# Will this change to a Trainium2 kernel pass its check?

The kernel runs 3 model parts in a row (ditl, santa, persimmon) on the 8 cores of one Trainium2 chip. It is written with Tile and Bass and kept as a source tree under src/, which a build step joins into one file. The check builds it, runs it in the instruction-level simulator with the race detector on, and compares the outputs with a reference. The source before the change passes.

## The change

~~~diff
--- a/src/ditl/layer.py
+++ b/src/ditl/layer.py
@@ -69,6 +69,7 @@
     load_next(env)
     ffn.up(env, m)
     weights.down(env, range(2, 8))
+    santa_weights.up(env, (0, 1, 2))
     ffn.down(env, m)
 def finish(env, cc, slot):
     m = env.ditl
--- a/src/persimmon/keys.py
+++ b/src/persimmon/keys.py
@@ -1,24 +1,17 @@
-from src.common.groups import Groups
-from src.common.section import section
 from src.common.types import BF16
-def unit(env, s, groups, n):
+def units(env, s, groups, ns):
     nc, c = env.nc, env.consts
-    pair = env.stream.get(f"c_k{n // 4}")[:, 2 * (n % 4) : 2 * (n % 4) + 2, :]
-    def matmuls(bank):
-        for i in range(8):
-            last = nc.tensor.transpose(bank.bitcast(BF16)[:, i * 128 : (i + 1) * 128], pair[:, i // 4, (i % 4) * 128 : (i % 4 + 1) * 128], c.ident[:])
-        return last
-    eng, up, copy = ((nc.vector, s.dve, nc.vector.tensor_copy), (nc.scalar, s.act, nc.scalar.copy))[n % 2 and n < 11]
-    groups.run(matmuls, (eng, up, lambda bank: [copy(pair.rearrange("p g f -> p (g f)"), bank.bitcast(BF16))]))
-def free(env, s, ns, banks):
-    kr = [env.stream.get(f"c_k{n // 4}") for n in ns]
-    s.free(s.pe, env.consts.ident, *kr)
-    for up in (s.dve, s.act):
-        s.free(up, *kr, *env.arena.banks(*banks))
-def turn(env, m, ns, which, banks):
-    with section(env, "c_keys", which) as s:
-        groups = Groups(env, s, banks)
-        for n in ns:
-            unit(env, s, groups, n)
-        free(env, s, ns[::4], banks)
+    for n in ns:
+        kr = env.stream.get(f"c_k{n // 4}")
+        pair = kr[:, 2 * (n % 4) : 2 * (n % 4) + 2, :]
+        def matmuls(bank):
+            for i in range(8):
+                last = nc.tensor.transpose(bank.bitcast(BF16)[:, i * 128 : (i + 1) * 128], pair[:, i // 4, (i % 4) * 128 : (i % 4 + 1) * 128], c.ident[:])
+            return last
+        eng, up, copy = ((nc.vector, s.dve, nc.vector.tensor_copy), (nc.scalar, s.act, nc.scalar.copy))[n % 2 and n < 11]
+        bank = env.arena.psum[groups.banks[groups.at % len(groups.banks)]]
+        groups.run(matmuls, (eng, up, lambda bank: [copy(pair.rearrange("p g f -> p (g f)"), bank.bitcast(BF16))]))
+        s.free(up, kr, bank)
+        s.free(s.pe, kr)
+    s.free(s.pe, c.ident)
 
--- a/src/persimmon/layer.py
+++ b/src/persimmon/layer.py
@@ -8,15 +8,12 @@
 def coefficients(env):
     prepare.coefficients(env, env.persimmon)
     consts.ready_pool(env)
-def turn_keys(env, ns, which, banks=(6, 7, 4, 5)):
-    keys.turn(env, env.persimmon, ns, which, banks)
-def turn_first_keys(env):
-    groups = []
-    def step(s, n):
-        groups or groups.append(Groups(env, s, (4, 5)))
-        keys.unit(env, s, groups[0], n)
-        if n == 3:
-            keys.free(env, s, [n], (4, 5))
+def turn_keys(env):
+    units, groups = iter(range(12)), {}
+    def step(s, n, banks):
+        if s not in groups:
+            groups[s] = Groups(env, s, banks)
+        keys.units(env, s, groups[s], [next(units) for _ in range(n)])
     return step
 def load_projection(env, i):
     weights.projection(env, i)
--- a/src/persimmon/weights.py
+++ b/src/persimmon/weights.py
@@ -1,14 +1,14 @@
 def keys(env, js):
     w = env.ins["persimmon_k_past"].rearrange("b h s d -> (b h s d)").rearrange("(g p f) -> p g f", p=128, f=512)
     for j in js:
-        env.stream.load(f"c_k{j}", [128, 8, 512], lambda t, j=j: [(t[:], w[:, 8 * j : 8 * j + 8, :])], slot=12 + j)
+        env.stream.load(f"c_k{j}", [128, 8, 512], lambda t, j=j: [(t[:], w[:, 8 * j : 8 * j + 8, :])], slot=(6, 12, 7)[j])
 def values(env, js):
     w = env.ins["persimmon_v_past"].rearrange("b h s d -> (b h s d)").rearrange("(g p f) -> p g f", p=128, f=512)
     for j in js:
-        env.stream.load(f"c_v{j}", [128, 8, 512], lambda t, j=j: [(t[:], w[:, 8 * j : 8 * j + 8, :])], slot=(8, 0, 1)[j])
+        env.stream.load(f"c_v{j}", [128, 8, 512], lambda t, j=j: [(t[:], w[:, 8 * j : 8 * j + 8, :])], slot=(8, 4, 5)[j])
 def projection(env, i):
     n = "qkv"[i]
     env.stream.load(f"c_w{n}", [128, 16, 256], lambda t: [(t[:], env.ins[f"persimmon_w_{n}"].rearrange("(p k) c -> p k c", k=16))], slot=9 + i)
 def out(env):
-    env.stream.load("c_o", [128, 16, 256], lambda t: [(t[:], env.ins["persimmon_w_o"].rearrange("(k p) c -> p k c", p=128))], slot=10)
+    env.stream.load("c_o", [128, 16, 256], lambda t: [(t[:], env.ins["persimmon_w_o"].rearrange("(k p) c -> p k c", p=128))], slot=13)
 
--- a/src/santa/layer.py
+++ b/src/santa/layer.py
@@ -14,7 +14,6 @@
     env.pack_b.turn(nc, env.arena.bank(3), env.consts.ident)
     fold.bias(env, m)
     weights.out(env)
-    persimmon_weights.keys(env, (1, 2))
 def give(cc, slot, m, g, t):
     exchange.scatter(cc, slot, getattr(m, f"zo{g}{t}")[:], getattr(m, f"po{g}{t}")[:], "R (S i) f -> S (R i) f", i=16)
 def attention_half(env):
@@ -34,14 +33,15 @@
         out.load(env, m)
         persimmon.load(env)
         env.stream.behind(m.xt1)
-        weights.up(env, range(4))
-        persimmon.turn_keys(env, range(4, 12), 0)
+        weights.up(env, (3,))
+        warm.up(env, 20, 3)
         qkv.first(env, m)
         products = out.Products(env, m)
         attention.early(env, m, products)
         for t in range(3):
             give(cc, 3 + t, m, 0, t)
         qkv.later(env, m)
+        warm.up(env, 6, 3, 2)
         sums(env, 0, 0, (6, 7))
         attention.late(env, m, products, second(env, 0))
         share(env, cc, 9, 0)
@@ -79,25 +79,24 @@
         share(env, cc, 0, 1)
         stream.sent(m.h21a, m.h21b)
         persimmon.coefficients(env)
-        persimmon_weights.keys(env, (0,))
+        persimmon_weights.keys(env, range(3))
+        for i in range(3):
+            persimmon.load_projection(env, i)
         ffn.up(env, m, 0, 3, b_up)
         stream.pause()
+        persimmon.load_values(env, (0,))
         ditl.finish(env, cc, 2)
+        keys = persimmon.turn_keys(env)
         for part in range(4):
-            ffn.up(env, m, 1, part, b_up)
+            ffn.up(env, m, 1, part, b_up, (lambda s: keys(s, 2, (6, 7))) if part else None)
             stream.pause()
-            if part < 3:
-                persimmon.load_projection(env, part)
-            else:
-                persimmon.load_values(env, (0,))
-            if part in (1, 2):
-                out.add_bias(env, m, part - 1, 6, 2)
-        down(env, cc, 3, 1, 2, 0, persimmon.turn_first_keys(env))
+            (lambda: persimmon.load_values(env, (1,)), lambda: persimmon.load_values(env, (2,)), lambda: persimmon.load_output(env), lambda: None)[part]()
+            if part in (0, 1):
+                out.add_bias(env, m, part, 2, 2)
+        down(env, cc, 3, 1, 2, 0, lambda s, n: keys(s, 1, (4, 5)))
         ditl.store(env, 0, 1)
-        persimmon.load_values(env, (1,))
-        down(env, cc, 4, 1, 0, 1, lambda s, n: ffn.add_up(env, m, s, 1, 2, 4, per.work) if n == 2 else None)
+        down(env, cc, 4, 1, 0, 1, lambda s, n: (lambda: keys(s, 1, (2, 3)), lambda: keys(s, 1, (2, 3)), lambda: ffn.add_up(env, m, s, 1, 2, 4, per.work), lambda: None)[n]())
         ditl.store(env, 2, 3)
-        persimmon.load_values(env, (2,))
         down(env, cc, 5, 1, 1, 0, persimmon.norm(env), [lambda: persimmon.share(env, cc, 6)])
         ditl.store(env, 4, 5, 6, 7)
         ffn.sums(env, m, 1, 0, 2, 4)
@@ -127,7 +126,6 @@
         persimmon.rotate(env)
         exchange.switch(env, persimmon.share_rows(env, cc, 0), *(to_core_0(env, cc, 1 + t, 1, t) for t in (2, 0, 1)))
         store(env, 5, 3, 4)
-        persimmon.load_output(env)
         down(env, cc, 5, 0, 1, 0, persimmon.score(env))
         persimmon.base(env)
         persimmon.maxima(env)
--- a/src/santa/plan.py
+++ b/src/santa/plan.py
@@ -1,7 +1,7 @@
 from src.common.types import BF16, F32, KB
 A = 4 * KB
 T = A + 196 * KB
-SLOTS = [A + (100 + 8 * i) * KB for i in range(12)]
+SLOTS = [A + (100 + 8 * i if i < 12 else 8 * i - 20) * KB for i in range(15)]
 ROWS = lambda at: ([128, 2048], BF16, at)
 TABLE = {
     "wf": ([128, 8, 512], BF16, A + 44 * KB),
@@ -33,7 +33,7 @@
     "mix1": ([128, 2, 384], BF16, A + 2 * KB),
     "pairs32": ([128, 128], F32, A + 27 * KB),
     "pairs16": ([128, 128], BF16, A + 27 * KB + 512),
-    "po00": ROWS(SLOTS[5]), "po01": ROWS(SLOTS[5] + 4 * KB), "po02": ROWS(SLOTS[6]),
+    "po00": ROWS(SLOTS[12]), "po01": ROWS(SLOTS[12] + 4 * KB), "po02": ROWS(SLOTS[6]),
     "po10": ROWS(SLOTS[6] + 4 * KB), "po11": ROWS(SLOTS[9]), "po12": ROWS(SLOTS[9] + 4 * KB),
     "zo00": ROWS(SLOTS[10]), "zo01": ROWS(SLOTS[10] + 4 * KB), "zo02": ROWS(SLOTS[11]),
     "zo10": ROWS(SLOTS[11] + 4 * KB), "zo11": ROWS(SLOTS[8]), "zo12": ROWS(SLOTS[8] + 4 * KB),
@@ -52,6 +52,6 @@
     **{f"part0{t}": ROWS(A + (52 + 4 * t) * KB) for t in range(3)},
     **{f"z{t}": ROWS(A + (64 + 4 * t) * KB) for t in range(3)},
     **{f"y1{t}": ([128, 1024], BF16, A + (10, 24, 0)[t] * KB) for t in range(3)},
-    **{f"y0{t}": ([128, 1024], BF16, SLOTS[3] + 2 * t * KB) for t in range(3)},
+    **{f"y0{t}": ([128, 1024], BF16, SLOTS[14] + 2 * t * KB) for t in range(3)},
 }
 
--- a/src/santa/weights.py
+++ b/src/santa/weights.py
@@ -7,8 +7,8 @@
     env.stream.load("b_o", [128, 2, 2048], lambda t: [(t[:], tiled(env.ins["santa_w_o"], 0, 2))], slot=7)
 def up(env, js):
     for j in js:
-        env.stream.load(f"b_up{j}", [128, 16, 256], lambda t, j=j: [(t[:], tiled(env.ins["santa_w_up"], 0, 16, (256 * j, 256 * j + 256)))], slot=j)
+        env.stream.load(f"b_up{j}", [128, 16, 256], lambda t, j=j: [(t[:], tiled(env.ins["santa_w_up"], 0, 16, (256 * j, 256 * j + 256)))], slot=(4, 5, 13, 14)[j])
 def down(env, js):
     for j in js:
-        env.stream.load(f"b_down{j}", [128, 2, 2048], lambda t, j=j: [(t[:], tiled(env.ins["santa_w_down"], 2 * j, 2))], slot=4 + j)
+        env.stream.load(f"b_down{j}", [128, 2, 2048], lambda t, j=j: [(t[:], tiled(env.ins["santa_w_down"], 2 * j, 2))], slot=j)
 
~~~

## Review

This first listing is to show which files src/ holds, so that the placement, stream and section code behind the moved slots and the interleaved key turns can be found.

~~~text
$ wc -l src/*
     1 src/NAME
   206 src/build.py
    28 src/common/arena.py
     6 src/common/bias.py
    15 src/common/columns.py
    58 src/common/consts.py
    10 src/common/env.py
    50 src/common/exchange.py
    18 src/common/groups.py
    53 src/common/norm.py
    26 src/common/section.py
    40 src/common/stream.py
     5 src/common/tokens.py
    15 src/common/types.py
    17 src/common/warm.py
     5 src/common/weights.py
    85 src/ditl/attention.py
     6 src/ditl/config.py
    54 src/ditl/ffn.py
    81 src/ditl/layer.py
    37 src/ditl/ln.py
    64 src/ditl/mod.py
    35 src/ditl/out.py
    72 src/ditl/pipeline.py
    48 src/ditl/plan.py
    94 src/ditl/qkv.py
    17 src/ditl/weights.py
    24 src/main.py
     5 src/persimmon/config.py
    23 src/persimmon/keys.py
    73 src/persimmon/layer.py
    25 src/persimmon/ln.py
    15 src/persimmon/out.py
    43 src/persimmon/plan.py
    25 src/persimmon/prepare.py
    23 src/persimmon/proj.py
    49 src/persimmon/rotate.py
    18 src/persimmon/scores.py
    28 src/persimmon/softmax.py
    57 src/persimmon/values.py
    13 src/persimmon/weights.py
   114 src/santa/attention.py
     5 src/santa/config.py
    89 src/santa/ffn.py
    39 src/santa/fold.py
   148 src/santa/layer.py
    58 src/santa/ln.py
    67 src/santa/out.py
    56 src/santa/plan.py
    58 src/santa/qkv.py
    13 src/santa/weights.py
     9 src/schedule.py
  2223 total
~~~

The listing shows src/common/stream.py with 40 lines, the likely home of the slot loads. This read is to show how a load into a slot waits for earlier owners of those bytes and which queue carries it.

~~~text
$ cat -n src/common/stream.py | sed -n '1,40p'
1	from src.common.types import BF16, KB
2	SLOT = 8 * KB
3	SLOTS = 12
4	RING = 104 * KB
5	CACHE = 80 * KB
6	class Stream:
7	    def __init__(self, env):
8	        self.env, self.loads = env, {}
9	        self.sems = [env.tc.alloc_semaphore(f"slot{i}") for i in range(SLOTS + 3)]
10	        self.gate, self.held = env.tc.alloc_semaphore("gate"), 0
11	        self.paused = env.tc.alloc_semaphore("paused")
12	    def behind(self, *sources):
13	        sp = self.env.nc.sync
14	        with self.env.tc.tile_critical(name="behind", done={(self.paused, 1): [t[:] for t in sources]}):
15	            sp.clobber_nop([sp.lower_ap(t[:]) for t in sources])
16	            sp.nop().then_inc(self.paused, 1)
17	    def sent(self, *sources):
18	        self.held += 1
19	        self.behind(*sources)
20	    def pause(self):
21	        self.held += 1
22	        with self.env.tc.tile_critical(name="pause", done={(self.paused, 1): []}):
23	            self.env.nc.sync.wait_ge(self.gate, self.held)
24	            self.env.nc.sync.nop().then_inc(self.paused, 1)
25	    def close(self):
26	        self.behind(*{t.name: t for t in self.loads.values()}.values())
27	    def go(self, engine):
28	        engine.nop().then_inc(self.gate, 1)
29	    def load(self, name, shape, srcs, slot):
30	        at = RING + slot * SLOT if slot < SLOTS else CACHE + (slot - SLOTS) * SLOT
31	        t = self.env.arena.place(f"w_{name}", shape, BF16, at)
32	        parts, done, sem = srcs(t), {}, self.sems[slot]
33	        with self.env.tc.tile_critical(name=f"load_{name}", done=done):
34	            for view, src in parts:
35	                self.env.nc.sync.dma_start(out=view, in_=src).then_inc(sem, 16)
36	            done[(sem, 16 * len(parts))] = [t[:]]
37	        self.loads[name] = t
38	        return t
39	    def get(self, name):
40	        return self.loads[name]
~~~

The listing shows src/common/section.py with 26 lines. This read is to show what a section is, and how s.free records a release and which semaphores it uses.

~~~text
$ cat -n src/common/section.py | sed -n '1,26p'
1	from contextlib import contextmanager
2	ENGINES = ("pe", "act", "dve", "pool", "sp")
3	class Count:
4	    def __init__(self, sem):
5	        self.sem, self.n = sem, 0
6	    def up(self, inst, by=1):
7	        inst.then_inc(self.sem, by)
8	        self.n += by
9	        return self.n
10	class Section:
11	    def __init__(self, sems, done):
12	        self.done = done
13	        for name, sem in zip(ENGINES, sems):
14	            setattr(self, name, Count(sem))
15	    def free(self, count, *tensors, at=None):
16	        self.done.setdefault((count.sem, count.n if at is None else at), []).extend(t[:] for t in tensors)
17	@contextmanager
18	def section(env, name, which=0):
19	    done = {}
20	    s = Section(env.sems[which], done)
21	    with env.tc.tile_critical(name=name, done=done):
22	        yield s
23	        for e in ENGINES:
24	            c = getattr(s, e)
25	            if c.n:
26	                done.setdefault((c.sem, c.n), [])
~~~

The listing shows src/common/groups.py with 18 lines, whose banks and at fields the changed key code reads. This read is to show whether those fields exist and how a bank is reused.

~~~text
$ cat -n src/common/groups.py | sed -n '1,18p'
1	class Groups:
2	    def __init__(self, env, s, banks):
3	        self.env, self.s, self.banks, self.at = env, s, banks, 0
4	        self.freed = {b: None for b in banks}
5	    def run(self, matmuls, *outs):
6	        b = self.banks[self.at % len(self.banks)]
7	        self.at += 1
8	        for count, n in self.freed[b] or ():
9	            self.env.nc.tensor.wait_ge(count.sem, n)
10	        bank = self.env.arena.bank(b)
11	        n = self.s.pe.up(matmuls(bank))
12	        self.freed[b] = []
13	        for engine, count, f in outs:
14	            engine.wait_ge(self.s.pe.sem, n)
15	            for inst in f(bank):
16	                count.up(inst)
17	            self.freed[b].append((count, count.n))
18	        return bank
~~~

The listing shows src/santa/layer.py with 148 lines. This read of the first part is to show the order of loads, sections and sends in the attention half.

~~~text
$ cat -n src/santa/layer.py | sed -n '1,75p'
1	from src.common import exchange, warm
2	from src.common.section import section
3	from src.common.types import ALL
4	from src.ditl import layer as ditl
5	from src.persimmon import layer as persimmon
6	from src.persimmon import weights as persimmon_weights
7	from src.santa import attention, ffn, fold, ln, out, plan, qkv, weights
8	def load(env):
9	    env.santa = env.arena.table("b", plan.TABLE)
10	    env.pack_b = fold.load(env, env.santa)
11	    out.build(env, env.santa)
12	def early(env):
13	    nc, m = env.nc, env.santa
14	    env.pack_b.turn(nc, env.arena.bank(3), env.consts.ident)
15	    fold.bias(env, m)
16	    weights.out(env)
17	    persimmon_weights.keys(env, (1, 2))
18	def give(cc, slot, m, g, t):
19	    exchange.scatter(cc, slot, getattr(m, f"zo{g}{t}")[:], getattr(m, f"po{g}{t}")[:], "R (S i) f -> S (R i) f", i=16)
20	def attention_half(env):
21	    tc, m, x = env.tc, env.santa, env.ditl.y
22	    landing = [m.xs0[:], m.xs1[:], m.kvs[:], m.h2s0a[:], m.h2s0b[:]] + [getattr(m, f"zo{g}{t}")[:] for g in range(2) for t in range(3)]
23	    with tc.collective(replica_groups=ALL, shared_outs=landing, sems=11) as cc:
24	        warm.up(env, 2, 7)
25	        ln.first(env, m, x)
26	        exchange.gather(cc, 0, m.xs0[:], m.xt0[:], "R p k i -> S p R k i")
27	        env.pack_b.out(env.nc, m.cols[:], "b_q", "b_m")
28	        fold.bias_out(env, m)
29	        qkv.keys_values(env, m)
30	        exchange.settle(env, m.xt0)
31	        exchange.gather(cc, 1, m.kvs[:], m.kv[:], "R p k t -> S p R k t")
32	        exchange.settle(env, m.kv)
33	        exchange.gather(cc, 2, m.xs1[:], m.xt1[:], "R p k i -> S p R k i")
34	        out.load(env, m)
35	        persimmon.load(env)
36	        env.stream.behind(m.xt1)
37	        weights.up(env, range(4))
38	        persimmon.turn_keys(env, range(4, 12), 0)
39	        qkv.first(env, m)
40	        products = out.Products(env, m)
41	        attention.early(env, m, products)
42	        for t in range(3):
43	            give(cc, 3 + t, m, 0, t)
44	        qkv.later(env, m)
45	        sums(env, 0, 0, (6, 7))
46	        attention.late(env, m, products, second(env, 0))
47	        share(env, cc, 9, 0)
48	        for t in range(3):
49	            give(cc, 6 + t, m, 1, t)
50	        env.stream.sent(m.po10, m.po11, m.po12)
51	        weights.down(env, range(4))
52	def sums(env, g, which, banks):
53	    with section(env, f"b_x1{g}", which) as s:
54	        for pair in range(2):
55	            out.add(env, env.santa, s, g, pair, env.ditl.y, banks[pair])
56	def second(env, g):
57	    c, at = env.consts, env.pack_b.at
58	    return ln.Second(env, env.santa, g, (c.power3, c.power4)[g], [at[n][0] for n in ("g_m", "b_m")])
59	def share(env, cc, slot, g):
60	    m = env.santa
61	    for i, part in enumerate("ab"):
62	        src = getattr(m, f"h2{g}{part}")
63	        exchange.gather(cc, slot + i, getattr(m, f"h2s{g}{part}")[:], src[:], "R p k i -> S p R k i")
64	        if i == 0:
65	            exchange.settle(env, src)
66	def up_half(env):
67	    tc, m, c, stream, per = env.tc, env.santa, env.consts, env.stream, env.persimmon
68	    b_up, one = env.pack_b.at["b_up"][0], second(env, 1)
69	    ffn.up_first(env, m, b_up)
70	    sums(env, 1, 2, (1, 3))
71	    landing = [t[:] for t in ffn.tokens(m, 1)] + [env.y0_all[:, :, :], m.z0[:], m.z1[:], m.z2[:], per.hs[:]]
72	    def level(s):
73	        one.spread(s)
74	        one.level(s)
75	    ffn.up(env, m, 0, 2, b_up, level)
~~~

This read of the second part of src/santa/layer.py is to show the order of loads, sections and sends in the feed-forward half, where the key turns move to.

~~~text
$ cat -n src/santa/layer.py | sed -n '76,148p'
76	    with tc.collective(replica_groups=ALL, shared_outs=landing, sems=7) as cc:
77	        with section(env, "b_ln2", 1) as s:
78	            one.turn(s)
79	        share(env, cc, 0, 1)
80	        stream.sent(m.h21a, m.h21b)
81	        persimmon.coefficients(env)
82	        persimmon_weights.keys(env, (0,))
83	        ffn.up(env, m, 0, 3, b_up)
84	        stream.pause()
85	        ditl.finish(env, cc, 2)
86	        for part in range(4):
87	            ffn.up(env, m, 1, part, b_up)
88	            stream.pause()
89	            if part < 3:
90	                persimmon.load_projection(env, part)
91	            else:
92	                persimmon.load_values(env, (0,))
93	            if part in (1, 2):
94	                out.add_bias(env, m, part - 1, 6, 2)
95	        down(env, cc, 3, 1, 2, 0, persimmon.turn_first_keys(env))
96	        ditl.store(env, 0, 1)
97	        persimmon.load_values(env, (1,))
98	        down(env, cc, 4, 1, 0, 1, lambda s, n: ffn.add_up(env, m, s, 1, 2, 4, per.work) if n == 2 else None)
99	        ditl.store(env, 2, 3)
100	        persimmon.load_values(env, (2,))
101	        down(env, cc, 5, 1, 1, 0, persimmon.norm(env), [lambda: persimmon.share(env, cc, 6)])
102	        ditl.store(env, 4, 5, 6, 7)
103	        ffn.sums(env, m, 1, 0, 2, 4)
104	        ffn.sums(env, m, 1, 1, 2, 2)
105	def down(env, cc, slot, g, t, which, between=None, ahead=()):
106	    m = env.santa
107	    part = ffn.down(env, m, g, t, which, between)
108	    for f in ahead:
109	        f()
110	    exchange.scatter(cc, slot, getattr(m, f"z{t}")[:], part[:], "R (S i) f -> S (R i) f", i=16)
111	    env.stream.sent(part)
112	def to_core_0(env, cc, slot, g, t):
113	    y, rows = getattr(env.santa, f"y{g}{t}"), (slice(16 * t + 64 * h, 16 * t + 64 * h + 16) for h in range(2))
114	    whole = env.y1[3 * g + t]
115	    return exchange.to_core_0(cc, slot, [([whole[h, r] for r in range(8)], y[at, :]) for h, at in enumerate(rows)], [whole[:, :, :, :]])
116	def store(env, *tiles):
117	    for tile in tiles:
118	        with exchange.on_core_0(env):
119	            rows = env.outs[1][128 * tile : 128 * tile + 128, :]
120	            for h in range(2):
121	                env.nc.sync.dma_start(out=rows[:, 1024 * h : 1024 * h + 1024].rearrange("(r i) f -> r i f", i=16), in_=env.y1[tile][h])
122	def down_half(env):
123	    tc, m, c, stream = env.tc, env.santa, env.persimmon, env.stream
124	    landing = [c.xr[:], c.mixes[:], c.ys[:], m.z0[:], m.z1[:], m.z2[:]] + [y[:, :, :, :] for y in env.y1]
125	    with tc.collective(replica_groups=ALL, shared_outs=landing, sems=12) as cc:
126	        down(env, cc, 4, 0, 0, 1, persimmon.project(env))
127	        persimmon.rotate(env)
128	        exchange.switch(env, persimmon.share_rows(env, cc, 0), *(to_core_0(env, cc, 1 + t, 1, t) for t in (2, 0, 1)))
129	        store(env, 5, 3, 4)
130	        persimmon.load_output(env)
131	        down(env, cc, 5, 0, 1, 0, persimmon.score(env))
132	        persimmon.base(env)
133	        persimmon.maxima(env)
134	        ffn.sums(env, m, 0, 0, 2, 4)
135	        exchange.switch(env, to_core_0(env, cc, 6, 0, 0))
136	        down(env, cc, 7, 0, 2, 1, persimmon.weigh(env))
137	        persimmon.weigh_rest(env)
138	        persimmon.mix(env, cc, 8)
139	        store(env, 0)
140	        ffn.sums(env, m, 0, 1, 2, 4)
141	        ffn.sums(env, m, 0, 2, 1, 4, go=True)
142	        last = persimmon.output(env, cc, 11)
143	        exchange.switch(env, to_core_0(env, cc, 9, 0, 1), to_core_0(env, cc, 10, 0, 2), last)
144	        stream.pause()
145	        store(env, 1)
146	        stream.close()
147	        store(env, 2)
148	        persimmon.finish(env)
~~~

The stream lines show that slots 12 to 14 start at CACHE and every load stands in a tile_critical section whose done names its tile; in the diff of plan.py SLOTS matches after the change (A plus 76, 84, 92 KB). Groups shows a bank waits for counts of its earlier readers within one Groups object. This read is to show where ffn.up and ffn.down call the passed functions, and on which banks and engines.

~~~text
$ cat -n src/santa/ffn.py | sed -n '1,80p'
1	from src.common.groups import Groups
2	from src.common.section import section
3	from src.common.types import ACT, ADD
4	from src.santa import config as cfg
5	FIRST, SECOND = [*range(0, 5), *range(8, 13)], [*range(5, 8), *range(13, 16)]
6	def moving(m, g, k):
7	    a, b = tokens(m, g)
8	    return a[:, :, FIRST.index(k), :] if k in FIRST else b[:, :, SECOND.index(k), :]
9	def tokens(m, g):
10	    return ((m.h2s0a, m.h2s0b), (m.h2s1a, m.h2s1b))[g]
11	def weights(env, n, k):
12	    return env.stream.get(f"b_up{n // 2}")[:, k, n % 2 * 128 : n % 2 * 128 + 128]
13	def up_first(env, m, bias):
14	    nc, a = env.nc, env.arena
15	    with section(env, "b_up0", 0) as s:
16	        for ks in (FIRST, SECOND):
17	            for n in range(4):
18	                for k in ks:
19	                    last = nc.tensor.matmul(a.bank(4 + n)[:, 0:384], weights(env, n, k), moving(m, 0, k), start=k == FIRST[0], stop=k == SECOND[-1])
20	                if ks is SECOND:
21	                    nc.scalar.wait_ge(s.pe.sem, s.pe.up(last))
22	                    s.act.up(gelu(env, m, s, 0, n, a.bank(4 + n), bias))
23	                    s.free(s.act, *a.banks(4 + n))
24	                    if n % 2:
25	                        s.free(s.act, getattr(m, f"hid0{n // 2}"))
26	        env.stream.go(nc.tensor)
27	        s.free(s.pe, *tokens(m, 0), *(env.stream.get(f"b_up{j}") for j in range(2)))
28	        s.free(s.act, m.cols)
29	def gelu(env, m, s, g, n, bank, bias):
30	    out = getattr(m, f"hid{g}{n // 2}")[:, n % 2, :].rearrange("p (t s i) -> p s t i", t=3, s=8)
31	    return env.nc.scalar.activation(out, bank[:, 0:384].rearrange("p (s t i) -> p s t i", s=8, t=3), ACT.Gelu_apprx_tanh, bias=m.cols[:, bias + n : bias + n + 1])
32	def up(env, m, g, part, bias, between=None):
33	    nc, a = env.nc, env.arena
34	    with section(env, f"b_up{g}{part}", part % 2) as s:
35	        groups = Groups(env, s, (4, 5))
36	        for n in (2 * part, 2 * part + 1):
37	            def matmuls(bank):
38	                for k in range(cfg.KT):
39	                    last = nc.tensor.matmul(bank[:, 0:384], weights(env, n, k), moving(m, g, k), start=k == 0, stop=k == cfg.KT - 1)
40	                return last
41	            groups.run(matmuls, (nc.scalar, s.act, lambda bank: [gelu(env, m, s, g, n, bank, bias)]))
42	            s.free(s.act, a.psum[4 + n % 2])
43	            if between and n % 2 == 0:
44	                between(s)
45	        if g == 0 and part == 3:
46	            nc.scalar.preload_act_table(ACT.Exp)
47	        env.stream.go(nc.tensor)
48	        s.free(s.pe, *tokens(m, g), env.stream.get(f"b_up{part}"))
49	        s.free(s.act, getattr(m, f"hid{g}{part}"), m.cols)
50	def down(env, m, g, t, which, between=None):
51	    nc, a, hids, part = env.nc, env.arena, [getattr(m, f"hid{g}{i}") for i in range(4)], getattr(m, f"part{g}{t}")
52	    ws = [env.stream.get(f"b_down{j}") for j in range(4)]
53	    with section(env, f"b_down{g}{t}", which) as s:
54	        groups = Groups(env, s, (6, 7))
55	        for nb in range(4):
56	            cols = slice(nb * 512, (nb + 1) * 512)
57	            def matmuls(bank):
58	                for k in range(cfg.HID):
59	                    last = nc.tensor.matmul(bank, hids[k // 2][:, k % 2, t * 128 : (t + 1) * 128], ws[k // 2][:, k % 2, cols], start=k == 0, stop=k == cfg.HID - 1)
60	                return last
61	            groups.run(matmuls, (nc.scalar, s.act, lambda bank: [nc.scalar.copy(part[:, cols], bank)]))
62	            s.free(s.act, a.psum[6 + nb % 2])
63	            out = s.act.n
64	            if between:
65	                between(s, nb)
66	        env.stream.go(nc.tensor)
67	        s.free(s.pe, *hids, *ws)
68	        s.free(s.act, part, at=out)
69	    return part
70	def add_up(env, m, s, g, t, b, stats=None, go=False):
71	    nc, a, z, y, x1 = env.nc, env.arena, getattr(m, f"z{t}"), getattr(m, f"y{g}{t}"), (m.x10, m.x11)[g]
72	    for pair in range(2):
73	        ps, cols = a.bank(b + pair), slice(512 * pair, 512 * pair + 512)
74	        for h in range(2):
75	            at = 512 * (pair + 2 * h)
76	            last = nc.tensor.matmul(ps[64 * h : 64 * h + 64], env.consts.fold[:, 48 * t : 48 * t + 64], z[:, at : at + 512], start=True, stop=True)
77	        if go and pair:
78	            env.stream.go(nc.tensor)
79	        nc.vector.wait_ge(s.pe.sem, s.pe.up(last))
80	        n = s.dve.up(nc.vector.tensor_tensor(out=y[:, cols], in0=ps, in1=x1[:, cols], op=ADD))
~~~

The change adds a load of three santa weight tiles in src/ditl/layer.py. This read is to show the order of loads around that place and whether the name santa_weights is imported there.

~~~text
$ cat -n src/ditl/layer.py | sed -n '1,80p'
1	from src.common import bias, columns, consts, exchange, tokens, warm
2	from src.common.types import ACT, ALL
3	from src.ditl import attention, ffn, ln, mod, out, plan, qkv, weights
4	from src.santa import weights as santa_weights
5	def start(env):
6	    nc, m = env.nc, env.ditl
7	    nc.scalar.preload_act_table(ACT.Tanh)
8	    mod.load(env, m)
9	    with env.tc.tile_critical(name="a_x", done={(env.loaded, 8 * 16): [m.x[:]]}):
10	        for eng, tiles in ((nc.scalar, (3, 4, 5, 7)), (nc.sync, (0, 1, 2, 6))):
11	            for tile in tiles:
12	                p = tokens.partition(tile)
13	                eng.dma_start(out=m.x[p : p + 16, :], in_=tokens.own_rows(env.ins["ditl_x"], env.pid, tile)).then_inc(env.loaded, 16)
14	    weights.mod(env, 0)
15	    weights.qkv(env)
16	    mod.load_first(env, m)
17	    qkv.load(env, m)
18	    pack = columns.Pack(m.rows)
19	    for name in ("b_mod", "b_up"):
20	        pack.load(nc.sync, name, env.ins["ditl_" + name])
21	    bias.load(nc.sync, m.brow, [env.ins[name][:] for name in ("ditl_b_o", "ditl_b_down")])
22	    mod.load_gates(env, m)
23	    return pack
24	def attention_half(env):
25	    nc, tc = env.nc, env.tc
26	    m = env.ditl = env.arena.table("a", plan.TABLE)
27	    nc.vector.memset(m.v[:], 1.0)
28	    landing = [m.z0[:], m.z1[:], m.xs0[:], m.xs1[:], m.mixes[:]]
29	    with tc.collective(replica_groups=ALL, shared_outs=landing, sems=5) as cc:
30	        pack = start(env)
31	        c = consts.build(env)
32	        mod.silu(env, m)
33	        ln.first(env, m)
34	        exchange.gather(cc, 0, m.z0[:], m.part0[:], "R i f -> S R (i f)")
35	        exchange.gather(cc, 1, m.xs0[:], m.xt0[:], "R p k i -> S p R k i")
36	        exchange.gather(cc, 2, m.xs1[:], m.xt1[:], "R p k i -> S p R k i")
37	        consts.build_rest(env)
38	        qkv.prepare(env, m)
39	        qkv.fold(env, m, 1)
40	        pack.turn(nc, env.arena.bank(7), c.ident)
41	        pack.out(nc, m.bmod[:], "b_mod", "b_up")
42	        consts.build_sums(env)
43	        warm.up(env, 6, 5)
44	        qkv.first(env, m)
45	        attention.early(env, m)
46	        qkv.second(env, m)
47	        env.stream.behind(m.xt0, m.xt1)
48	        weights.mod(env, 1)
49	        weights.out(env)
50	        weights.up(env, range(0, 6))
51	        attention.run(env, m)
52	        exchange.gather(cc, 3, m.z1[:], m.part1[:], "R i f -> S R (i f)")
53	        for g, mix in enumerate((m.mix0, m.mix1)):
54	            exchange.scatter(cc, 4, m.mixes[:, :, g, :], mix[:], "R p (S i) -> S p R i", wait=g == 1, acquire=m.mixes[:])
55	        mod.gate(env, m, 0, 0)
56	        mod.columns(env, m, 1)
57	        warm.up(env, 13, 7, 0)
58	def feed_forward_half(env, load_next):
59	    m = env.ditl
60	    out.run(env, m)
61	    mod.gate(env, m, 1, 0)
62	    warm.up(env, 3, 7, 0)
63	    out.norm_second(env, m)
64	    warm.up(env, 4, 7)
65	    env.stream.behind(m.mix0, m.mix1)
66	    weights.up(env, (6, 7))
67	    weights.down(env, (0, 1))
68	    santa_weights.projections(env)
69	    load_next(env)
70	    ffn.up(env, m)
71	    weights.down(env, range(2, 8))
72	    ffn.down(env, m)
73	def finish(env, cc, slot):
74	    m = env.ditl
75	    exchange.switch(env, exchange.to_core_0(cc, slot, [([env.y0_all[r] for r in range(8)], m.y[:])], [env.y0_all[:, :, :]]))
76	def store(env, *tiles):
77	    for tile in tiles:
78	        p = tokens.partition(tile)
79	        with exchange.on_core_0(env):
80	            rows = env.outs[0][128 * tile : 128 * tile + 128, :].rearrange("(r i) f -> r i f", i=16)
~~~

The new slots lie in the band from CACHE on, used by ditl before. This read of src/ditl/plan.py is to show which ditl tiles lie in A plus 76 KB to A plus 100 KB.

~~~text
$ cat -n src/ditl/plan.py | sed -n '1,48p'
1	from src.common.types import BF16, F32, KB
2	A = 4 * KB
3	TABLE = {
4	    "x": ([128, 1024], BF16, A),
5	    "x1": ([128, 1024], F32, A + 2 * KB),
6	    "xn": ([128, 1024], BF16, A + 6 * KB),
7	    "work": ([128, 64], F32, A + 8 * KB),
8	    "own": ([128, 32], F32, A + 8 * KB + 256),
9	    "cond": ([1, 128], BF16, A + 40 * KB),
10	    "th": ([1, 128], F32, A + 41 * KB),
11	    "srow": ([1, 128], BF16, A + 42 * KB),
12	    "sc": ([128, 1], BF16, A + 8 * KB + 448),
13	    "cols": ([128, 48], F32, A + 8 * KB + 480),
14	    "bmod": ([128, 80], F32, A + 8 * KB + 672),
15	    "rows": ([80, 128], BF16, A + 9 * KB + 32),
16	    "part0": ([16, 128], BF16, A + 9 * KB + 288),
17	    "part1": ([32, 128], BF16, A + 9 * KB + 544),
18	    "y": ([128, 1024], BF16, A + 10 * KB),
19	    "pt": ([128, 2, 8, 512], BF16, A + 12 * KB),
20	    "xs0": ([128, 8, 8, 64], BF16, A + 12 * KB),
21	    "xs1": ([128, 8, 8, 64], BF16, A + 20 * KB),
22	    **{f"hid{i}": ([128, 8, 128], BF16, A + (28 + 2 * i) * KB) for i in range(4)},
23	    "wf": ([128, 3, 8, 128], BF16, A + 28 * KB),
24	    **{f"xt{g}": ([128, 8, 64], BF16, A + (34 + g) * KB) for g in range(2)},
25	    "sh": ([128, 8], BF16, A + 36 * KB),
26	    "bm1": ([128, 2, 8], BF16, A + 36 * KB + 32),
27	    "qkb": ([128, 2], F32, A + 36 * KB + 64),
28	    "b3": ([1, 3, 128], BF16, A + 36 * KB + 128),
29	    "vrow": ([1, 128], BF16, A + 36 * KB + 896),
30	    "brow": ([128, 1024], BF16, A + 76 * KB),
31	    "q": ([128, 2, 2, 8, 64], BF16, A + 44 * KB),
32	    "k": ([128, 2, 2, 8, 64], BF16, A + 48 * KB),
33	    "v": ([128, 8, 2, 65], BF16, A + 52 * KB),
34	    "mw": ([128, 4, 128], BF16, A + 54 * KB + 256),
35	    "mixq": ([128, 8, 128], BF16, A + 55 * KB + 256),
36	    "rec": ([128, 4, 4], F32, A + 57 * KB + 256),
37	    "mx": ([128, 2, 4], F32, A + 57 * KB + 320),
38	    "mix0": ([128, 512], BF16, A + 58 * KB),
39	    "mix1": ([128, 512], BF16, A + 59 * KB),
40	    "mixes": ([128, 8, 2, 64], BF16, A + 60 * KB),
41	    "h2": ([128, 8, 128], BF16, A + 62 * KB),
42	    "gate0": ([128, 1024], F32, A + 68 * KB),
43	    "gate1": ([128, 1024], F32, A + 72 * KB),
44	    "tmp": ([128, 1024], F32, A + 80 * KB),
45	    "z0": ([8, 2048], BF16, A + 84 * KB),
46	    "z1": ([8, 4096], BF16, A + 88 * KB),
47	    "bgate": ([1, 2, 1024], BF16, A + 96 * KB),
48	}
~~~

The ditl table shows brow, tmp, z0, z1 and bgate in the band A plus 76 to 100 KB, and santa_weights is imported in src/ditl/layer.py. This read is to show the slots of the ditl down and out weights, which may meet slots 4, 5 and 13 at the new early load.

~~~text
$ cat -n src/ditl/weights.py | sed -n '1,17p'
1	from src.common.weights import tiled
2	def mod(env, part):
3	    cols = (slice(0, 2048), slice(2048, 6144))[part]
4	    env.stream.load(f"a_mod{part}", [128, cols.stop - cols.start], lambda t: [(t[:], env.ins["ditl_w_mod"][:, cols])], slot=(0, 6)[part])
5	def rows(env, name, slots, js=None):
6	    for j in js if js is not None else range(len(slots)):
7	        env.stream.load(f"a_{name}{j}", [128, 4, 1024], lambda t, j=j: [(t[:], tiled(env.ins[f"ditl_w_{name}"], 4 * j, 4))], slot=slots[j])
8	def qkv(env):
9	    env.stream.load("a_qkv", [128, 3, 8, 128], lambda t: [(t[:, i], env.ins[f"ditl_w_{n}"].rearrange("(p k) c -> p k c", k=8)) for i, n in enumerate("qkv")], slot=2)
10	def out(env):
11	    rows(env, "o", (8, 9))
12	def up(env, js):
13	    for j in js:
14	        part = (512 * j, 512 * j + 512)
15	        env.stream.load(f"a_up{j}", [128, 8, 512], lambda t, part=part: [(t[:], tiled(env.ins["ditl_w_up"], 0, 8, part))], slot=(10, 11, 0, 1, 2, 3, 4, 5)[j])
16	def down(env, js):
17	    rows(env, "down", (7, 6, 10, 11, 0, 1, 2, 3), js)
~~~

The ditl down weights sit in slots 7, 6, 10, 11 and 0 to 3, so slots 4 and 5 have a_up6 and a_up7 as last owners. Open hazards: slots 4, 5, 13 and 14, live banks 2 to 7, zo tiles under early projection loads, gate cycles. What banks and tiles does out.add_bias touch?

~~~text
$ cat -n src/santa/out.py | sed -n '1,67p'
1	from src.common import bias
2	from src.common.section import section
3	from src.common.types import ADD
4	def load(env, m):
5	    halves = [env.ins[name][h : h + 1024] for name in ("santa_b_o", "santa_b_down") for h in (0, 1024)]
6	    bias.load(env.nc.sync, m.brow, halves)
7	def build(env, m):
8	    nc, c = env.nc, env.consts
9	    for lo in (0, 64):
10	        rows = slice(lo, lo + 64)
11	        wide = lambda t: t[rows, rows].unsqueeze(1).broadcast_to([64, 2, 64])
12	        nc.vector.tensor_scalar_mul(m.pairs32[rows].rearrange("p (b f) -> p b f", b=2), wide(c.ident32), 0.5)
13	        nc.vector.tensor_copy(m.pairs16[rows].rearrange("p (b f) -> p b f", b=2), wide(c.ident))
14	class Products:
15	    def __init__(self, env, m):
16	        self.env, self.m, self.at = env, m, 0
17	    def run(self, s, b, dve=True):
18	        nc, m, w, t, nb = self.env.nc, self.m, self.env.stream.get("b_o"), self.at // 4, self.at % 4
19	        mix, part, bank, j = (m.mix0, m.mix1)[t // 3], getattr(m, f"po{t // 3}{t % 3}"), self.env.arena.bank(b), t % 3
20	        for h in range(2):
21	            last = nc.tensor.matmul(bank, mix[:, h, 128 * j : 128 * j + 128], w[:, h, 512 * nb : 512 * nb + 512], start=h == 0, stop=h == 1)
22	        eng, count, copy = ((nc.scalar, s.act, nc.scalar.copy), (nc.vector, s.dve, nc.vector.tensor_copy))[self.at % 2 and dve]
23	        eng.wait_ge(s.pe.sem, s.pe.up(last))
24	        n = count.up(copy(part[:, 512 * nb : 512 * nb + 512], bank))
25	        s.free(count, part, self.env.arena.psum[b])
26	        s.free(s.pe, mix, w)
27	        self.at += 1
28	        return count, n
29	    def one(self, s, b, busy):
30	        if b in busy:
31	            count, n = busy[b]
32	            self.env.nc.tensor.wait_ge(count.sem, n)
33	        busy[b] = self.run(s, b, dve=False)
34	def add(env, m, s, g, pair, x, b):
35	    nc, c = env.nc, env.consts
36	    ps, own, cols = env.arena.bank(b), slice(64 * g, 64 * g + 64), slice(512 * pair, 512 * pair + 512)
37	    nc.tensor.matmul(ps, m.pairs16[own], x[own, cols], start=True, stop=False, skip_group_check=True)
38	    halves = [(h, slice(64 * h, 64 * h + 48)) for h in range(2)]
39	    for h, rows in halves:
40	        nc.tensor.matmul(ps[rows], c.ones[32 * h : 32 * h + 1, 0:48], m.brow[32 * h : 32 * h + 1, cols], start=False, stop=False, skip_group_check=True)
41	    zs = [getattr(m, f"zo{g}{t}") for t in range(3)]
42	    for t in range(3):
43	        for h, rows in halves:
44	            last = nc.tensor.matmul(ps[rows], c.fold[:, 48 * t : 48 * t + 48], zs[t][:, 512 * (pair + 2 * h) : 512 * (pair + 2 * h) + 512], start=False, stop=t == 2, skip_group_check=True)
45	    nc.vector.wait_ge(s.pe.sem, s.pe.up(last))
46	    n = s.dve.up(nc.vector.bn_stats(out=work(m, g)[:, 6 * pair : 6 * pair + 6], in_=ps))
47	    nc.scalar.wait_ge(s.dve.sem, n)
48	    x1 = (m.x10, m.x11)[g]
49	    s.act.up(nc.scalar.copy(x1[:, cols], ps))
50	    s.free(s.pe, m.pairs16, x, m.brow, c.ones, c.fold, *zs)
51	    s.free(s.dve, m.work)
52	    s.free(s.act, x1, *env.arena.banks(b))
53	def work(m, g):
54	    return m.work[:, 32 * g : 32 * g + 32]
55	def add_bias(env, m, g, first, which=0):
56	    nc, a, c, x1 = env.nc, env.arena, env.consts, (m.x10, m.x11)[g]
57	    with section(env, "b_bd", which) as s:
58	        for pair in range(2):
59	            b, cols = first + pair, slice(512 * pair, 512 * pair + 512)
60	            for h in range(2):
61	                p = slice(64 + 32 * h, 65 + 32 * h)
62	                last = nc.tensor.matmul(a.bank(b)[64 * h : 64 * h + 64], c.ones[p, 0:64], m.brow[p, cols], start=True, stop=True)
63	            nc.vector.wait_ge(s.pe.sem, s.pe.up(last))
64	            s.dve.up(nc.vector.tensor_tensor(out=x1[:, cols], in0=a.bank(b), in1=x1[:, cols], op=ADD))
65	            s.free(s.dve, *a.banks(b))
66	        s.free(s.pe, m.brow, c.ones)
67	        s.free(s.dve, x1)
~~~

add_bias reads m.brow, c.ones and x1, no zo tile. Slots 4 and 5 get b_up0 and b_up1 while a_up6 and a_up7 are their last owners. This read of src/ditl/ffn.py is to show whether ffn.up releases those two tiles, and until when ditl keeps the tmp and brow bytes.

~~~text
$ cat -n src/ditl/ffn.py | sed -n '1,54p'
1	from src.common import bias, norm
2	from src.common.section import section
3	from src.common.types import ACT
4	from src.ditl import out
5	from src.santa import fold
6	def hidden(m):
7	    return [getattr(m, f"hid{i}") for i in range(4)]
8	def up(env, m):
9	    nc, a = env.nc, env.arena
10	    with section(env, "a_up") as s:
11	        freed = []
12	        for j in range(8):
13	            ps, w, hid = a.bank(4 + j % 4), env.stream.get(f"a_up{j}"), hidden(m)[j // 2]
14	            if j >= 4:
15	                nc.tensor.wait_ge(s.act.sem, freed[j - 4])
16	            for i in range(4):
17	                for k in range(8):
18	                    last = nc.tensor.matmul(ps[:, i * 128 : (i + 1) * 128], w[:, k, i * 128 : (i + 1) * 128], m.h2[:, k, :], start=k == 0, stop=k == 7)
19	            nc.scalar.wait_ge(s.pe.sem, s.pe.up(last))
20	            s.free(s.pe, w)
21	            for i in range(4):
22	                n = 4 * j + i
23	                s.act.up(nc.scalar.activation(hid[:, n % 8, :], ps[:, i * 128 : (i + 1) * 128], ACT.Gelu_apprx_tanh, bias=m.bmod[:, 48 + n : 49 + n]))
24	            freed.append(s.act.n)
25	            if j >= 4:
26	                s.free(s.act, *a.banks(4 + j % 4))
27	            if j % 2:
28	                s.free(s.act, hid)
29	        s.free(s.pe, m.h2)
30	        s.free(s.act, m.bmod)
31	def down(env, m):
32	    nc, a, c, work = env.nc, env.arena, env.consts, env.santa.work
33	    fold.weights(env, env.santa)
34	    with section(env, "a_down", 1) as s:
35	        banks = [a.bank((0, 1, 5)[i])[:, 0 : cols.stop - cols.start] for i, cols in enumerate(out.PARTS)]
36	        def product(i, k):
37	            w = env.stream.get(f"a_down{k // 4}")
38	            return nc.tensor.matmul(banks[i], hidden(m)[k // 8][:, k % 8, :], w[:, k % 4, out.PARTS[i]], start=False, stop=k == 31)
39	        for i, cols in enumerate(out.PARTS):
40	            bias.start(nc, banks[i], c.ones, m.brow, 1, cols)
41	        for k in range(24):
42	            for i in range(3):
43	                last = product(i, k)
44	            if k % 4 == 3:
45	                s.pe.up(last)
46	                s.free(s.pe, env.stream.get(f"a_down{k // 4}"))
47	        for i, cols in enumerate(out.PARTS):
48	            for k in range(24, 32):
49	                last = product(i, k)
50	            s.pe.up(last)
51	            out.residual(env, m, s, m.y, m.x1, cols, banks[i], m.gate1)
52	            norm.stats(nc, s, m.y[:, cols], work, i)
53	        s.free(s.pe, *hidden(m), m.brow, c.ones, *(env.stream.get(f"a_down{j}") for j in (6, 7)))
54	        s.free(s.dve, m.tmp, m.x1, m.gate1, m.y, work, *a.banks(0, 5))
~~~

ditl/ffn.py line 20 releases a_up6 and a_up7 in ffn.up. Lines 70 to 80 of santa/ffn.py were read, 81 to 89 and prepare.py were not opened. Does the changed kernel pass the check?

## Verdict

1. The change moves weights among slots 0 to 14, loads b_up0 to b_up2 before ditl's ffn.down, and turns the keys inside santa's ffn.up and ffn.down.
2. Slots 4 and 5: ditl/weights.py puts a_up6 and a_up7 there, released at ditl/ffn.py line 20; a_down uses neither. Slot 13 starts at A+84 KB, where tmp ends (80 plus 4 KB). For slots 4 and 5 SP waits on ffn.up, which needs no later load: no cycle.
3. Slots 4, 5 and 13 get c_v1, c_v2 and c_o after b_up0, b_up1 and b_up2 are released by santa/ffn.py line 48. Slot 14 keeps b_up3 until up(1,3); y0 is written later. stream.py and plan.py agree on 76, 84 and 92 KB.
4. Earlier c_w loads on slots 9 to 11 meet po11, po12, zo00, zo01, zo02 and zo10; sums releases zo (out.py line 50), and add_bias reads no zo.
5. Banks: keys use 6 and 7 beside 4 and 5, then 4 and 5 beside 6 and 7, then 2 and 3 beside 4 to 7. Each unit frees its bank; Groups orders reuse.
6. Counts: 3 times 2, plus 4, plus 2 make 12 units; go and pause stay paired.
7. The weightiest risk, a missed release in the mixed sections, is closed by s.free of kr, bank and ident. prepare.py and build.py stay unread, likely harmless.

Forecast: passes.

## The check

~~~text
tile_stack_ditl_santa_persimmon.py: 50 modules, 2057 lines
Relative error of output 0 in the simulator: 2.409e-03
Relative error of output 1 in the simulator: 4.859e-03
Relative error of output 2 in the simulator: 5.126e-03
1 passed
~~~

## What the pass rests on

The check passed with errors up to 5.126e-03. A buffer choice that may carry the safety is y0 at SLOTS[14], since b_down3 now occupies slot 3 until down(0,2). Does ffn.sums write y00 through add_up?

~~~text
$ cat -n src/santa/ffn.py | sed -n '50,89p'
50	def down(env, m, g, t, which, between=None):
51	    nc, a, hids, part = env.nc, env.arena, [getattr(m, f"hid{g}{i}") for i in range(4)], getattr(m, f"part{g}{t}")
52	    ws = [env.stream.get(f"b_down{j}") for j in range(4)]
53	    with section(env, f"b_down{g}{t}", which) as s:
54	        groups = Groups(env, s, (6, 7))
55	        for nb in range(4):
56	            cols = slice(nb * 512, (nb + 1) * 512)
57	            def matmuls(bank):
58	                for k in range(cfg.HID):
59	                    last = nc.tensor.matmul(bank, hids[k // 2][:, k % 2, t * 128 : (t + 1) * 128], ws[k // 2][:, k % 2, cols], start=k == 0, stop=k == cfg.HID - 1)
60	                return last
61	            groups.run(matmuls, (nc.scalar, s.act, lambda bank: [nc.scalar.copy(part[:, cols], bank)]))
62	            s.free(s.act, a.psum[6 + nb % 2])
63	            out = s.act.n
64	            if between:
65	                between(s, nb)
66	        env.stream.go(nc.tensor)
67	        s.free(s.pe, *hids, *ws)
68	        s.free(s.act, part, at=out)
69	    return part
70	def add_up(env, m, s, g, t, b, stats=None, go=False):
71	    nc, a, z, y, x1 = env.nc, env.arena, getattr(m, f"z{t}"), getattr(m, f"y{g}{t}"), (m.x10, m.x11)[g]
72	    for pair in range(2):
73	        ps, cols = a.bank(b + pair), slice(512 * pair, 512 * pair + 512)
74	        for h in range(2):
75	            at = 512 * (pair + 2 * h)
76	            last = nc.tensor.matmul(ps[64 * h : 64 * h + 64], env.consts.fold[:, 48 * t : 48 * t + 64], z[:, at : at + 512], start=True, stop=True)
77	        if go and pair:
78	            env.stream.go(nc.tensor)
79	        nc.vector.wait_ge(s.pe.sem, s.pe.up(last))
80	        n = s.dve.up(nc.vector.tensor_tensor(out=y[:, cols], in0=ps, in1=x1[:, cols], op=ADD))
81	        if stats is not None:
82	            nc.vector.wait_ge(s.dve.sem, n)
83	            s.dve.up(nc.vector.bn_stats(out=stats[:, 6 * pair : 6 * pair + 6], in_=y[:, cols]))
84	            s.free(s.dve, stats)
85	    s.free(s.dve, *a.banks(b, b + 1), y, x1)
86	    s.free(s.pe, z, env.consts.fold)
87	def sums(env, m, g, t, which, b, go=False):
88	    with section(env, f"b_sum{g}{t}", which) as s:
89	        add_up(env, m, s, g, t, b, go=go)
~~~

The y0 tiles are the ones whose place would be taken back to slot 3. This listing over src/ is to show where SLOTS and the y0 names stand in the changed tree and whether the y0 line occurs once.

~~~text
$ grep -rnE 'SLOTS|y0\{t\}|y\{g\}\{t\}' src
src/common/stream.py:3:SLOTS = 12
src/common/stream.py:9:        self.sems = [env.tc.alloc_semaphore(f"slot{i}") for i in range(SLOTS + 3)]
src/common/stream.py:30:        at = RING + slot * SLOT if slot < SLOTS else CACHE + (slot - SLOTS) * SLOT
src/santa/layer.py:112:    y, rows = getattr(env.santa, f"y{g}{t}"), (slice(16 * t + 64 * h, 16 * t + 64 * h + 16) for h in range(2))
src/santa/plan.py:4:SLOTS = [A + (100 + 8 * i if i < 12 else 8 * i - 20) * KB for i in range(15)]
src/santa/plan.py:36:    "po00": ROWS(SLOTS[12]), "po01": ROWS(SLOTS[12] + 4 * KB), "po02": ROWS(SLOTS[6]),
src/santa/plan.py:37:    "po10": ROWS(SLOTS[6] + 4 * KB), "po11": ROWS(SLOTS[9]), "po12": ROWS(SLOTS[9] + 4 * KB),
src/santa/plan.py:38:    "zo00": ROWS(SLOTS[10]), "zo01": ROWS(SLOTS[10] + 4 * KB), "zo02": ROWS(SLOTS[11]),
src/santa/plan.py:39:    "zo10": ROWS(SLOTS[11] + 4 * KB), "zo11": ROWS(SLOTS[8]), "zo12": ROWS(SLOTS[8] + 4 * KB),
src/santa/plan.py:55:    **{f"y0{t}": ([128, 1024], BF16, SLOTS[14] + 2 * t * KB) for t in range(3)},
src/santa/ffn.py:71:    nc, a, z, y, x1 = env.nc, env.arena, getattr(m, f"z{t}"), getattr(m, f"y{g}{t}"), (m.x10, m.x11)[g]
src/persimmon/plan.py:2:from src.santa.plan import SLOTS
src/persimmon/plan.py:22:    "ys": ([48, 8, 256], BF16, SLOTS[9]),
~~~

Lines 80 and 89 of src/santa/ffn.py answered: ffn.sums writes y through add_up, and plan.py line 55 is the one place of y0. With y0 back in slot 3, does the matmul on b_down3 in down(0,2) read bytes last written through y00?

Placing y0 at SLOTS[14] keeps y00 off b_down3, which the change moves to slot 3. src/santa/layer.py writes y00 in ffn.sums(0, 0) and still reads b_down3 in down(0, 2) (lines 134 and 136 before the change). With y0 left at SLOTS[3], y00 covers the first 2 KB of b_down3 in each partition. The listed lines load b_down3 no second time in between, so down(0, 2) should stop in the simulator on a read of bytes last written through another tensor.

~~~diff
--- a/src/santa/plan.py
+++ b/src/santa/plan.py
@@ -52,6 +52,6 @@
     **{f"part0{t}": ROWS(A + (52 + 4 * t) * KB) for t in range(3)},
     **{f"z{t}": ROWS(A + (64 + 4 * t) * KB) for t in range(3)},
     **{f"y1{t}": ([128, 1024], BF16, A + (10, 24, 0)[t] * KB) for t in range(3)},
-    **{f"y0{t}": ([128, 1024], BF16, SLOTS[14] + 2 * t * KB) for t in range(3)},
+    **{f"y0{t}": ([128, 1024], BF16, SLOTS[3] + 2 * t * KB) for t in range(3)},
 }
 
~~~

Bad read: the build should pass, and the run should stop at a PE matmul of down(0, 2) that reads w_b_down3, with a message that its bytes are potentially conflicting with b_y00. The printed lines should show no deadlock and no race report.

~~~text
tile_stack_ditl_santa_persimmon.py: 50 modules, 2057 lines
E   concourse.bass_interp.WorkerFailure: Worker process crashed during simulation: 1 (exit code 1), 2 (exit code 1), 4 (exit code 1), 5 (exit code 1), 8 (exit code 1)
E   Worker 1 raised RuntimeError: Attempt to read data for sbuf tensor timed_kernel/w_b_down3_3006 (id: 221) accessed memory that's potentially conflicting with
E     - timed_kernel/b_y00_1422 (debug: Some(OpDebugInfo(OpDebugInfoData { op_name: None, tensorizer_id: None, filename: Some("tile_stack_ditl_santa_persimmon.py"), lineno: Some(36), bass_funcname: Some("common_arena__Arena.place"), kernel_name: Some("test_tile_stack_ditl_santa_persimmon:timed_kernel"), 
E    [len(self.mem_ids) = 231]
E   caused by RuntimeError: in instruction I-6109: OpDebugInfo(OpDebugInfoData { op_name: None, tensorizer_id: None, filename: Some("tile_stack_ditl_santa_persimmon.py"), lineno: Some(1718), bass_funcname: Some("santa_ffn__down.<locals>.matmuls"), kernel_name: Some("test_tile_stack_ditl_santa_persimmon:timed_kernel"), 
E   (The other workers' errors are in this exception's `raised`, and on stderr.)
1 failed
~~~

## Why

In src/santa/plan.py the change moves y0 from SLOTS[3] to SLOTS[14], while src/santa/weights.py moves b_down3 from slot 7 to slot 3 and b_up3 from slot 3 to slot 14. The changed kernel passed. With y0 alone put back at SLOTS[3], the run stopped in the matmuls of santa's ffn.down: a read of w_b_down3 met bytes potentially conflicting with b_y00. src/santa/layer.py writes y00 in ffn.sums(0, 0) before down(0, 2) reads b_down3; the message does not name which down call stopped. The runs do not isolate the other moved slots, the key turns or their banks.

In the versions that passed, y0 shared its slot with b_up3, last read in ffn.up(1, 3) before y0 is written; the version that failed put y0 on b_down3, which a later ffn.down still read.

Read before the verdict: src/common/stream.py:1-40, src/common/section.py:1-26, src/common/groups.py:1-18, src/santa/layer.py:1-75, src/santa/layer.py:76-148, src/santa/ffn.py:1-80, src/ditl/layer.py:1-80, src/ditl/plan.py:1-48, src/ditl/weights.py:1-17, src/santa/out.py:1-67, src/ditl/ffn.py:1-54.
